# Will this change to a Trainium2 kernel pass its check?

The kernel runs 4 model parts in a row (moonenc, mixerb, ret350, qwenmoe) on the 8 cores of one Trainium2 chip. It is written with Tile and Bass and kept as a source tree under src/, which a build step joins into one file. The check builds it, runs it in the instruction-level simulator with the race detector on, and compares the outputs with a reference. The source before the change passes.

## The change

~~~diff
--- a/src/common/arena.py
+++ b/src/common/arena.py
@@ -5,7 +5,7 @@
 SMALL_MOONENC, SMALL_MIXERB, SMALL_RET350, SMALL_QWENMOE = 4608, 7168, 13824, 14336
 HAND = 19456
 WORK = 26752
-SPARE = WORK + 27 * 1024
+SPARE = WORK + 24192
 LAND = 60416
 LAND_MIXERB = LAND + 18944
 TABLES_RET350 = LAND + 22016
--- a/src/common/consts.py
+++ b/src/common/consts.py
@@ -9,11 +9,12 @@
         ("mv", [128, 8], F32),
     ]
 def build(nc, c):
+    nc.gpsimd.memset(c["minus_half"], -0.5)
     nc.gpsimd.memset(c["ones"], 1.0)
-    nc.gpsimd.memset(c["minus_half"], -0.5)
     nc.gpsimd.affine_select(
         c["ident"], c["ones"], pattern=[[-1, 128]], compare_op=ALU.is_equal, fill=0.0, base=0, channel_multiplier=1
     )
+def build_late(nc, c):
     nc.gpsimd.memset(c["pick"], 1.0)
     nc.gpsimd.affine_select(
         c["pick"], c["pick"], pattern=[[-1, 24], [0, 80]], compare_op=ALU.is_equal, fill=0.0, base=0, channel_multiplier=1
--- /dev/null
+++ b/src/common/warm.py
@@ -0,0 +1,8 @@
+def run(k, count, pair, half=1):
+    moving = k.c["ones"].unsqueeze(1).to_broadcast([128, 4, 128])
+    out = k.arena.bank(pair, half).rearrange("p (a b) -> p a b", a=4)
+    with k.tc.tile_critical(name="warm", done={(k.warm, 1): [k.c["ones"], k.arena.pairs[pair][:]]}):
+        for i in range(count):
+            mm = k.nc.tensor.matmul(out, k.c["ones"], moving, start=True, stop=True)
+        mm.then_inc(k.warm, 1)
+
--- a/src/mixerb/load.py
+++ b/src/mixerb/load.py
@@ -1,4 +1,4 @@
-from src.mixerb.config import OWN, TB, WIDTH
+from src.mixerb.config import OWN, WIDTH
 from src.moonenc.config import SEGMENTS
 def small(k, t):
     nc, ins = k.nc, k.ins
@@ -19,13 +19,14 @@
     for at, n, first in SEGMENTS:
         rows = ins["mixerb_w_tu0"][first : first + 8 * n, :].rearrange("(r t) f -> t r f", t=n)
         out.append((t["w_tu0"], t["w_tu0"][at : at + n], rows))
-    for at, n, first in SEGMENTS:
-        for b in range(TB):
-            cols = ins["mixerb_w_td0"][b * 128 : b * 128 + 128, first : first + 8 * n].rearrange("p (r t) -> p r t", t=n)
-            out.append((t["w_td0"], t["w_td0"][:, b, :, at : at + n], cols))
+    out.append((t["td_raw"], t["td_raw"], ins["mixerb_w_td0"].rearrange("(b p) n -> p b n", p=128)))
     out.append((t["w_c0up"], t["w_c0up"], ins["mixerb_w_c0up"].rearrange("(b p) n -> p b n", p=128)))
     return out
 def down(k, t):
     src = k.ins["mixerb_w_c0down"].rearrange("(b p) n -> p b n", p=128)
     return [(t["w_c0down"], t["w_c0down"][:, 6 * i : 6 * i + 6], src[:, 6 * i : 6 * i + 6]) for i in range(4)]
+def owner_order(k, t):
+    for at, n, first in SEGMENTS:
+        src = t["td_raw"][:, :, first : first + 8 * n].rearrange("p b (r t) -> p b r t", t=n)
+        k.nc.gpsimd.tensor_copy(t["w_td0"][:, :, :, at : at + n], src)
 
--- a/src/mixerb/plan.py
+++ b/src/mixerb/plan.py
@@ -35,6 +35,7 @@
     t = a.pack(arena.SMALL_MIXERB, arena.SMALL_RET350, SMALL)
     t |= a.pack(arena.HAND + 1664, arena.WORK, [("xm", [OWN, WIDTH], BF16), ("y1", [OWN, 1024], BF16)])
     t |= a.pack(arena.SLOT_C, arena.SLAB, WEIGHTS)
+    t |= a.pack(arena.SPARE + 5632, arena.LAND, [("td_raw", [128, TB, 8 * OWN], BF16)])
     t |= a.pack(arena.SLOT_A, arena.SLOT_B, [("w_c0down", [128, FB, WIDTH], BF16)])
     t |= a.pack(arena.WORK, arena.LAND, WORK)
     t |= a.pack(arena.LAND_MIXERB, arena.TABLES_RET350, LAND)
--- a/src/mixerb/run.py
+++ b/src/mixerb/run.py
@@ -3,6 +3,7 @@
 def prepare(k, t):
     k.nc.gpsimd.tensor_copy(t["gb32"][:, 0, :], t["g_c0"])
     k.nc.gpsimd.tensor_copy(t["gb32"][:, 1, :], t["b_c0"])
+    load.owner_order(k, t)
 def mix(k, t):
     rows.run(k, k.ticks[0], t)
     exchange.scatter(k, "rows", t["h_all"], t["hm"], "R p (S c) -> S p R c")
--- a/src/moonenc/load.py
+++ b/src/moonenc/load.py
@@ -1,9 +1,9 @@
 from concourse import bass
 from src.common.types import ALU
 from src.moonenc.config import HEAD, KB, SEGMENTS
-def tokens(k, engine, dst, name):
+def tokens(k, engine, pid, dst, name):
     for at, rows, first in SEGMENTS:
-        engine.dma_start(out=dst[at : at + rows, :], in_=k.ins[name][bass.ds(first + k.pid * rows, rows), :])
+        engine.dma_start(out=dst[at : at + rows, :], in_=k.ins[name][bass.ds(first + pid * rows, rows), :])
 def weights(k, w, i):
     out = []
     for n in ("w_k", "w_v", "w_q", "w_o", "w_up"):
@@ -24,7 +24,7 @@
         nc.vector.tensor_copy(c2[:, :, j], t["cos"])
     nc.vector.tensor_scalar(s2[:, :, 0], t["sin"], -1.0, None, op0=ALU.mult)
     nc.vector.tensor_copy(s2[:, :, 1], t["sin"])
-    nc.gpsimd.memset(t["qk"], 0.0)
-    nc.gpsimd.memset(t["qT"], 0.0)
-    nc.gpsimd.memset(t["v"].rearrange("p (h e) -> p h e", e=HEAD + 1)[:, :, HEAD], 1.0)
+    nc.vector.memset(t["qk"], 0.0)
+    nc.vector.memset(t["qT"], 0.0)
+    nc.vector.memset(t["v"].rearrange("p (h e) -> p h e", e=HEAD + 1)[:, :, HEAD], 1.0)
 
--- a/src/moonenc/normed.py
+++ b/src/moonenc/normed.py
@@ -1,18 +1,18 @@
 from src.common import norm, transposes
 from src.common.types import ALU
 from src.moonenc.config import EPS, KB, NB, OWN
-def run(k, s, t, gain):
+def run(k, s, t, x, gain):
     nc, a = k.nc, k.arena
     ps = a.bank16(0, 0)[0:KB, 0 : NB * OWN].rearrange("p (b t) -> p b t", t=OWN)
     done = {}
     with k.tc.tile_critical(name="normed", done=done):
-        norm.moments(k, s, [t["x"]], EPS, 0)
-        norm.apply(k, s, t["x"], t["h"], 1)
+        norm.moments(k, s, [x], EPS, 0)
+        norm.apply(k, s, x, t["h"], 1)
         nc.tensor.wait_ge(s.dve, 4)
         transposes.blocks(nc, ps, t["h"], k.c["ident"], KB).then_inc(s.pe, 1)
         nc.vector.wait_ge(s.pe, 1)
         nc.vector.tensor_tensor(t["hT"], ps, gain.unsqueeze(2).to_broadcast([KB, NB, OWN]), op=ALU.mult).then_inc(s.dve, 1)
-        done[s.dve, 5] = [t["x"], k.c["stats"], k.c["mv"], t["h"], t["hT"], t["gain"], a.pairs[0][:]]
+        done[s.dve, 5] = [x, k.c["stats"], k.c["mv"], t["h"], t["hT"], t["gain"], a.pairs[0][:]]
         done[s.pool, 1] = [k.c["mv"], k.c["minus_half"]]
         done[s.pe, 1] = [t["h"], k.c["ident"], a.pairs[0][:]]
 
--- a/src/moonenc/run.py
+++ b/src/moonenc/run.py
@@ -1,13 +1,19 @@
 from src.common import exchange
-from src.moonenc import attention, ffn, normed, output, qkv
-def project(k, t, w, i):
-    normed.run(k, k.ticks[0], t, t["gain"][:, 0, i, :])
+from src.moonenc import attention, ffn, load, normed, output, qkv
+def start(k, t):
+    normed.run(k, k.ticks[0], t, t["x16"], t["gain"][:, 0, 0, :])
+    load.tables(k, t)
+    k.nc.vector.tensor_copy(t["x"], t["x16"])
+def normed_rows(k, t, which, i):
+    normed.run(k, k.ticks[which], t, t["x"], t["gain"][:, which, i, :])
+def project(k, t, w):
     qkv.run(k, k.ticks[1], t, w)
+def send(k, t, w, i):
     exchange.gather(k, f"k{i}", w["k_all"], t["kT"], "R p f -> S p R f")
     exchange.gather(k, f"v{i}", w["v_all"], t["v"], "R (j i) e -> S (R i) j e", sizes={"i": 16})
 def finish(k, t, w, i, whole, to):
     attention.run(k, k.ticks[2], t, w)
     output.run(k, k.ticks[0], t, w)
-    normed.run(k, k.ticks[1], t, t["gain"][:, 1, i, :])
+    normed_rows(k, t, 1, i)
     ffn.run(k, k.ticks[2], t, w, i, whole, to)
 
--- a/src/ret350/load.py
+++ b/src/ret350/load.py
@@ -27,22 +27,20 @@
             at = bass.ds(half * 32 + 16 * u, 16)
             nc.vector.tensor_copy(dst[:, u], t[n + "_k"].rearrange("p (r g) -> p r g", g=64)[:, :, at])
     nc.vector.tensor_copy(t["ld"], t["ld16"])
-    nc.gpsimd.memset(t["foff"][:, 0:1], 0.0)
-    nc.gpsimd.memset(t["foff"][:, 1:2], 256.0)
-    off = t["foff"][:, bass.ds(half, 1)]
+    nc.gpsimd.iota(t["gap0"], pattern=[[16, 2], [32, 8], [1, 16]], base=0, channel_multiplier=0)
+    for g in range(4):
+        for f in range(2):
+            out = t["off0"][32 * g : 32 * g + 32, f, :]
+            nc.gpsimd.iota(out, pattern=[[-64, 4]], base=256 * f - 256 * (g % 2) - 32 * (g // 2), channel_multiplier=-1)
+    nc.vector.tensor_copy(t["gap1"], t["gap0"])
+    nc.vector.tensor_copy(t["off1"], t["off0"].rearrange("p f c -> p (f c)"))
+    nc.vector.tensor_copy(t["off"], t["off1"][:, bass.ds(half * 4, 4)])
     for c in range(4):
-        for g in range(4):
-            rows = slice(32 * g, 32 * g + 32)
-            for u in range(2):
-                out = t["gap0"][rows].rearrange("p (u r i) -> p u r i", u=2, i=16)[:, u]
-                first = 16 * u - 256 * (g % 2) - 32 * (g // 2) - 64 * c
-                nc.gpsimd.iota(out, pattern=[[32, 8], [1, 16]], base=first, channel_multiplier=-1)
-        fade = t["fade"][:, c, :]
-        nc.vector.tensor_copy(t["gap1"], t["gap0"])
+        fade, off = t["fade"][:, c, :], t["off"][:, c : c + 1]
         nc.vector.tensor_scalar(t["gap2"], t["gap1"], off, 0.0, op0=ALU.add, op1=ALU.max)
         nc.scalar.activation(fade, t["gap2"], ACT.Exp, scale=t["ld"])
-        nc.vector.tensor_scalar(t["gap2"], t["gap1"], off, 0.0, op0=ALU.add, op1=ALU.is_ge)
-        nc.vector.scalar_tensor_tensor(fade, t["gap2"], K_SCALE, fade, op0=ALU.mult, op1=ALU.mult)
+        nc.vector.tensor_scalar(t["gap3"], t["gap1"], off, 0.0, op0=ALU.add, op1=ALU.is_ge)
+        nc.vector.scalar_tensor_tensor(fade, t["gap3"], K_SCALE, fade, op0=ALU.mult, op1=ALU.mult)
     nc.gpsimd.memset(t["sel"], 0.0)
     by_row = k.c["ident"].rearrange("p (h f i) -> p f i h", h=4, f=2)
     with nc.allow_low_precision(reason="zeros and ones"):
--- a/src/ret350/plan.py
+++ b/src/ret350/plan.py
@@ -5,7 +5,9 @@
     ("rg16", [128, 2, NB], BF16),
     ("ld16", [128, 1], BF16),
     ("ld", [128, 1], F32),
-    ("foff", [128, 2], F32),
+    ("off0", [128, 2, 4], I32),
+    ("off1", [128, 8], F32),
+    ("off", [128, 4], F32),
     ("sel", [128, 2, OWN], BF16),
 ]
 SCRATCH = [
@@ -59,7 +61,8 @@
 def place(a):
     t = a.pack(arena.SMALL_RET350, arena.SMALL_QWENMOE, SMALL)
     t |= a.pack(arena.HAND + 5248, arena.WORK, [("y2", [OWN, WIDTH], BF16)])
-    t |= a.pack(arena.SPARE, arena.LAND, SCRATCH)
+    t |= a.pack(arena.SPARE, arena.SPARE + 5632, SCRATCH)
+    t["gap3"] = a.put("gap3", [128, Q], F32, arena.SPARE)
     t |= a.pack(arena.TABLES_RET350, arena.SLOT_A, TABLES)
     t |= a.pack(arena.SLOT_B, arena.SLOT_C, WEIGHTS)
     t |= a.pack(arena.SLOT_C, arena.SLAB, [("rw_up", [128, NB, FF], BF16)])
--- a/src/schedule.py
+++ b/src/schedule.py
@@ -1,4 +1,5 @@
-from src.common import arena, consts, exchange, stream, ticks
+from src.common import arena, consts, exchange, stream, ticks, warm
+from src.common.types import ACT
 from src.mixerb import load as mixerb_load
 from src.mixerb import plan as mixerb_plan
 from src.mixerb import run as mixerb
@@ -18,8 +19,7 @@
         self.tc, self.nc, self.ins, self.outs = tc, tc.nc, ins, outs
         self.arena = arena.Arena(self.nc)
         self.c = self.arena.pack(arena.CONST, arena.SMALL_MOONENC, consts.plan())
-        self.pid = self.nc.partition_id()
-        self.half = self.pid % 2
+        self.warm = tc.alloc_semaphore("warm")
         self.landed = {}
         self.ticks, self.ring = ticks.alloc(tc), stream.ring(tc)
         self.rows = exchange.rows_buffers(self.nc, {"y0": [80, 416], "y1": [80, 768], "y2": [64, 1024]})
@@ -35,23 +35,33 @@
         nc = k.nc
         l0, l1 = (moonenc_load.weights(k, w, i) for i, w in enumerate(layers))
         stream.issue(k, nc.scalar, l0[0:3], 0)
-        moonenc_load.tokens(k, nc.sync, me["x16"], "moonenc_x")
-        moonenc_load.tokens(k, nc.scalar, me["cos"], "moonenc_cos")
-        moonenc_load.tokens(k, nc.scalar, me["sin"], "moonenc_sin")
+        k.pid = nc.sync.partition_id()
+        moonenc_load.tokens(k, nc.sync, k.pid, me["x16"], "moonenc_x")
+        pid = nc.scalar.partition_id()
+        moonenc_load.tokens(k, nc.scalar, pid, me["cos"], "moonenc_cos")
+        moonenc_load.tokens(k, nc.scalar, pid, me["sin"], "moonenc_sin")
         moonenc_load.small(k, me)
         consts.build(nc, k.c)
-        moonenc_load.tables(k, me)
-        nc.vector.tensor_copy(me["x"], me["x16"])
-        moonenc.project(k, me, layers[0], 0)
+        nc.scalar.activation(k.c["minus_half"][:, 1:2], k.c["minus_half"][:, 0:1], ACT.Exp)
+        warm.run(k, 16, 3)
+        moonenc.start(k, me)
+        warm.run(k, 8, 3)
+        moonenc.project(k, me, layers[0])
+        moonenc.send(k, me, layers[0], 0)
+        consts.build_late(nc, k.c)
+        warm.run(k, 24, 3)
         stream.issue(k, nc.sync, l0[3:] + l1[0:3], 3, after="v0")
         mixerb_load.small(k, mx)
         ret350_load.small(k, rt)
         qwenmoe_load.small(k, qw)
         stream.issue(k, nc.sync, l1[3:], 9)
         moonenc.finish(k, me, layers[0], 0, me["x"], me["x"])
-        moonenc.project(k, me, layers[1], 1)
+        moonenc.normed_rows(k, me, 0, 1)
+        moonenc.project(k, me, layers[1])
+        moonenc.send(k, me, layers[1], 1)
         stream.issue(k, nc.sync, mixerb_load.weights(k, mx) + mixerb_load.down(k, mx)[0:3], 12, after="v1")
         mixerb.prepare(k, mx)
+        k.half = nc.vector.partition_id() % 2
         ret350_load.tables(k, rt)
         qwenmoe_load.tables(k, qw)
         moonenc.finish(k, me, layers[1], 1, mx["xm"], mx["xm"][:, 0:416])
@@ -61,10 +71,9 @@
         mixerb.mlp(k, mx)
         exchange.store_rows(k, "y0", mx["xm"][:, 0:416], k.outs[0])
         ret350.project(k, rt, mx["y1"])
-        stream.issue(k, nc.sync, ret350_load.weights(k, rt, ("w_up",)), 34, after="hr")
+        stream.issue(k, nc.sync, ret350_load.weights(k, rt, ("w_up", "w_down")), 34, after="hr")
         ret350.retain(k, rt)
-        stream.issue(k, nc.sync, ret350_load.weights(k, rt, ("w_down",)), 35, after="po")
-        stream.issue(k, nc.sync, qwenmoe_load.weights(k, qw), 36)
+        stream.issue(k, nc.sync, qwenmoe_load.weights(k, qw), 36, after="po")
         ret350.finish(k, rt, mx["y1"])
         exchange.store_rows(k, "y1", mx["y1"][:, 0:768], k.outs[1])
         qwenmoe_load.fold(k, qw)
~~~

## Review

The diff reorders the memsets in consts.build, and schedule.py now lets the scalar engine write column 1 of minus_half while the new warm.run multiplies ones. How wide are minus_half and ones in src/common/consts.py, which constants now wait for build_late, and what else writes them there?

~~~text
$ cat -n src/common/consts.py | sed -n '1,40p'
1	from src.common.types import ALU, BF16, F32
2	def plan():
3	    return [
4	        ("ident", [128, 128], BF16),
5	        ("ones", [128, 128], BF16),
6	        ("minus_half", [128, 8], F32),
7	        ("pick", [24, 24, 80], BF16),
8	        ("stats", [128, 24], F32),
9	        ("mv", [128, 8], F32),
10	    ]
11	def build(nc, c):
12	    nc.gpsimd.memset(c["ones"], 1.0)
13	    nc.gpsimd.memset(c["minus_half"], -0.5)
14	    nc.gpsimd.affine_select(
15	        c["ident"], c["ones"], pattern=[[-1, 128]], compare_op=ALU.is_equal, fill=0.0, base=0, channel_multiplier=1
16	    )
17	    nc.gpsimd.memset(c["pick"], 1.0)
18	    nc.gpsimd.affine_select(
19	        c["pick"], c["pick"], pattern=[[-1, 24], [0, 80]], compare_op=ALU.is_equal, fill=0.0, base=0, channel_multiplier=1
20	    )
~~~

minus_half is [128, 8] F32 and ones is [128, 128] BF16; lines 11-20 write both on gpsimd and build_late takes pick. The diff's exp of -0.5 would put about 0.61 in column 1. Where does src/ read minus_half, pick and ones, and where do partition_id, k.pid and k.half occur?

~~~text
$ grep -rnE 'minus_half|"pick"|"ones"|"mv"|partition_id|k\.pid|k\.half|self\.pid|self\.half' src
src/qwenmoe/output.py:5:    at = bass.ds((k.pid % 4) * COLS, COLS)
src/qwenmoe/project.py:21:            nc.tensor.matmul(ps, k.c["ones"][0:1, :], t["b_v"], start=True, stop=False)
src/qwenmoe/project.py:29:        done[s.pe, 4] = [*(t[n] for n in ("wf_k", "wf_q", "wf_v", "nk", "b_v")), k.c["ones"], *(a.pairs[i][:] for i in (1, 2, 3))]
src/qwenmoe/rows.py:23:        done[s.pool, 1] = [t["qss"], k.c["minus_half"]]
src/mixerb/tokens.py:21:                nc.tensor.matmul(out, bias, k.c["ones"][0:1, 0:CH], start=r % 4 == 0, stop=False, skip_group_check=True)
src/mixerb/tokens.py:33:        done[s.pe, 5] = [t["u"], t["w_td0"], t["b_td0"], k.c["ones"], *(p[:] for p in a.pairs[0:3])]
src/mixerb/rows.py:6:    xm, mv = t["xm"], k.c["mv"][0:OWN]
src/mixerb/rows.py:18:        done[s.pool, 1] = [k.c["mv"], k.c["minus_half"]]
src/mixerb/rows.py:19:        done[s.dve, 7] = [t["xm"], k.c["stats"], k.c["mv"], t["part"], t["hm"], t["g_t0"], t["b_t0"]]
src/mixerb/channels.py:25:        done[s.dve, 9] = [t["z_all"], t["xm"], x2, k.c["stats"], k.c["mv"], t["hm2"], t["hmT"], t["gb32"], a.pairs[0][:]]
src/mixerb/channels.py:27:        done[s.pool, 1] = [k.c["mv"], k.c["minus_half"]]
src/mixerb/channels.py:36:            nc.tensor.matmul(ps, t["b_c0up"], k.c["pick"][:, lo:hi, :], start=True, stop=False, skip_group_check=True)
src/mixerb/channels.py:49:            nc.tensor.matmul(out, k.c["ones"][0:1, 0:OWN], t["b_c0down"][:, cols], start=True, stop=False)
src/mixerb/channels.py:57:        done[s.pe, 4] = [t["hmT"], t["w_c0up"], t["b_c0up"], k.c["pick"]]
src/mixerb/channels.py:59:        done[s.pe, 6] = [t["mhid"], t["w_c0down"], t["b_c0down"], k.c["ones"], *(p[:] for p in a.pairs[1:4])]
src/schedule.py:21:        self.pid = self.nc.partition_id()
src/schedule.py:22:        self.half = self.pid % 2
src/ret350/mix.py:8:    mv = k.c["mv"]
src/ret350/mix.py:51:        done[s.pool, 1] = [mv, k.c["minus_half"]]
src/ret350/rows.py:21:        done[s.pool, 1] = [ss, k.c["minus_half"]]
src/ret350/head.py:64:        at = bass.ds(k.half * 32 + 16 * u, 16)
src/ret350/ffn.py:52:        done[s.pool, 1] = [ss, k.c["minus_half"]]
src/ret350/load.py:16:    half = k.half
src/common/norm.py:4:    stats, mv = k.c["stats"][rows], k.c["mv"][rows]
src/common/norm.py:14:    mv = k.c["mv"][rows_of(x)]
src/common/norm.py:18:    half = k.c["minus_half"][rows_of(x), 0 : x.shape[1]]
src/common/consts.py:5:        ("ones", [128, 128], BF16),
src/common/consts.py:6:        ("minus_half", [128, 8], F32),
src/common/consts.py:7:        ("pick", [24, 24, 80], BF16),
src/common/consts.py:9:        ("mv", [128, 8], F32),
src/common/consts.py:12:    nc.gpsimd.memset(c["ones"], 1.0)
src/common/consts.py:13:    nc.gpsimd.memset(c["minus_half"], -0.5)
src/common/consts.py:15:        c["ident"], c["ones"], pattern=[[-1, 128]], compare_op=ALU.is_equal, fill=0.0, base=0, channel_multiplier=1
src/common/consts.py:17:    nc.gpsimd.memset(c["pick"], 1.0)
src/common/consts.py:19:        c["pick"], c["pick"], pattern=[[-1, 24], [0, 80]], compare_op=ALU.is_equal, fill=0.0, base=0, channel_multiplier=1
src/moonenc/normed.py:15:        done[s.dve, 5] = [t["x"], k.c["stats"], k.c["mv"], t["h"], t["hT"], t["gain"], a.pairs[0][:]]
src/moonenc/normed.py:16:        done[s.pool, 1] = [k.c["mv"], k.c["minus_half"]]
src/moonenc/attention.py:36:        done[s.pe, 15] = [w["k_all"], w["v_all"], t["keys"], t["qT"], t["diag"], t["pT"], k.c["ones"], *(p[:] for p in a.pairs)]
src/moonenc/attention.py:63:            nc.tensor.matmul(out, k.c["ones"], t["diag"][:, c, :], start=False, stop=False, skip_group_check=True)
src/moonenc/attention.py:66:        mm = nc.tensor.matmul(out, k.c["ones"], rest, start=False, stop=True, skip_group_check=True)
(45 lines in all)
~~~

src/common/norm.py:18 slices minus_half from column 0 to x.shape[1], so a reader wider than one column would meet the exp result. Other open hazards: k.half loaded on vector, k.pid on sync, td_raw bytes, PSUM pair 3. How does norm.py raise to the power, and who supplies x?

~~~text
$ cat -n src/common/norm.py | sed -n '1,45p'
1	from src.common.types import ALU
2	def moments(k, s, parts, eps, dve):
3	    nc, n, rows = k.nc, len(parts), rows_of(parts[0])
4	    stats, mv = k.c["stats"][rows], k.c["mv"][rows]
5	    for i, part in enumerate(parts):
6	        nc.vector.bn_stats(stats[:, 6 * i : 6 * i + 6], part).then_inc(s.dve, 1)
7	    nc.vector.wait_ge(s.dve, dve + n)
8	    nc.vector.bn_aggr(mv[:, 0:2], stats[:, 0 : 6 * n]).then_inc(s.dve, 1)
9	    nc.vector.wait_ge(s.dve, dve + n + 1)
10	    nc.vector.tensor_scalar(mv[:, 2:3], mv[:, 1:2], eps, None, op0=ALU.add).then_inc(s.dve, 1)
11	    nc.gpsimd.wait_ge(s.dve, dve + n + 2)
12	    power(k, s, mv[:, 3:4], mv[:, 2:3])
13	def apply(k, s, x, h, pool):
14	    mv = k.c["mv"][rows_of(x)]
15	    k.nc.vector.wait_ge(s.pool, pool)
16	    k.nc.vector.tensor_scalar(h, x, mv[:, 0:1], mv[:, 3:4], op0=ALU.subtract, op1=ALU.mult).then_inc(s.dve, 1)
17	def power(k, s, out, x):
18	    half = k.c["minus_half"][rows_of(x), 0 : x.shape[1]]
19	    k.nc.gpsimd.tensor_tensor(out, x, half, op=ALU.pow).then_inc(s.pool, 1)
20	def rows_of(x):
21	    return slice(x.start_partition(), x.start_partition() + x.shape[0])
~~~

The printed grep lists src/ret350/mix.py:8 and 51 among the readers of mv and minus_half; norm.py lines 17-19, printed above, raise x on gpsimd to the power held in minus_half from column 0 to x.shape[1]. What width of mv does mix.py hand over for the power, and on which engine?

~~~text
$ cat -n src/ret350/mix.py | sed -n '1,58p'
1	from src.common import norm, transposes
2	from src.common.types import ACT, ALU
3	from src.ret350.config import EPS_LN, WIDTH
4	def run(k, s, t):
5	    nc, a = k.nc, k.arena
6	    mix = a.bank(3)
7	    outs = [a.bank(1), a.bank(2)]
8	    mv = k.c["mv"]
9	    done = {}
10	    with k.tc.tile_critical(name="ret_mix", done=done):
11	        for u in range(2):
12	            for c in range(4):
13	                mm = nc.tensor.matmul(mix[:, u, :], t["rp"][:, c, u * 128 : u * 128 + 128], t["vv"][:, c, :], start=c == 0, stop=c == 3)
14	            mm.then_inc(s.pe, 1)
15	        for u in range(2):
16	            nc.vector.wait_ge(s.pe, 1 + u)
17	            nc.vector.bn_stats(k.c["stats"][:, 6 * u : 6 * u + 6], mix[:, u, :]).then_inc(s.dve, 1)
18	        for u in range(2):
19	            nc.vector.wait_ge(s.dve, 1 + u)
20	            nc.vector.bn_aggr(mv[:, 4 * u : 4 * u + 2], k.c["stats"][:, 6 * u : 6 * u + 6]).then_inc(s.dve, 1)
21	        by_u = mv.rearrange("p (u f) -> p f u", f=4)
22	        nc.vector.wait_ge(s.dve, 4)
23	        nc.vector.tensor_scalar(by_u[:, 2, :], by_u[:, 1, :], EPS_LN, 4.0, op0=ALU.add, op1=ALU.mult).then_inc(s.dve, 1)
24	        nc.gpsimd.wait_ge(s.dve, 5)
25	        norm.power(k, s, by_u[:, 3, :], by_u[:, 2, :])
26	        for u in range(2):
27	            mean = mv[:, 4 * u : 4 * u + 1]
28	            nc.vector.scalar_tensor_tensor(t["m"][:, u, :], mix[:, u, :], mean, t["sg"][:, u, :], op0=ALU.subtract, op1=ALU.mult).then_inc(s.dve, 1)
29	        for u in range(2):
30	            ps = a.bank16(0, u)[:, 0:512].rearrange("p (j q) -> p j q", q=128)
31	            nc.tensor.wait_ge(s.dve, 6 + u)
32	            transposes.blocks(nc, ps, t["m"][:, u, :], k.c["ident"], 128).then_inc(s.pe, 1)
33	            nc.vector.wait_ge(s.pe, 3 + u)
34	            nc.vector.tensor_copy(t["mT"][:, :, u * 128 : u * 128 + 128], ps).then_inc(s.dve, 1)
35	        for u in range(2):
36	            nc.tensor.wait_ge(s.dve, 8 + u)
37	            for half in range(2):
38	                for j in range(4):
39	                    lhs, rhs = t["mT"][:, j, u * 128 : u * 128 + 128], t["rw_o"][:, j, half * 512 : half * 512 + 512]
40	                    mm = nc.tensor.matmul(outs[u][:, half, :], lhs, rhs, start=j == 0, stop=j == 3)
41	            mm.then_inc(s.pe, 1)
42	        for u in range(2):
43	            po = t["po"].rearrange("p (u h n) -> p u h n", u=2, h=2)[:, u]
44	            scale = mv[:, 4 * u + 3 : 4 * u + 4]
45	            nc.scalar.wait_ge(s.pe, 5 + u)
46	            nc.scalar.wait_ge(s.pool, 1)
47	            nc.scalar.activation(po[:, 0], outs[u][:, 0, :], ACT.Copy, scale=scale).then_inc(s.act, 1)
48	            nc.vector.wait_ge(s.pe, 5 + u)
49	            nc.vector.wait_ge(s.pool, 1)
50	            nc.vector.tensor_scalar(po[:, 1], outs[u][:, 1, :], scale, None, op0=ALU.mult).then_inc(s.dve, 1)
51	        done[s.pool, 1] = [mv, k.c["minus_half"]]
52	        done[s.act, 2] = [t["po"], mv, a.pairs[1][:], a.pairs[2][:]]
53	        done[s.pe, 6] = [t["rp"], t["vv"], t["m"], t["mT"], t["rw_o"], k.c["ident"], *(p[:] for p in a.pairs)]
54	        done[s.dve, 11] = [k.c["stats"], mv, t["m"], t["sg"], t["mT"], t["po"], *(p[:] for p in a.pairs)]
~~~

norm.py lines 17-19 use minus_half columns 0 to x.shape[1] as exponent, and mix.py lines 21-25 pass two columns, so column 1 would act as 0.61. Does src/common/arena.py show how put and pack place td_raw and gap3?

~~~text
$ cat -n src/common/arena.py | sed -n '1,60p'
1	import math
2	from src.common.types import BF16, BYTES, F32
3	SLAB = 207 * 1024
4	CONST = 0
5	SMALL_MOONENC, SMALL_MIXERB, SMALL_RET350, SMALL_QWENMOE = 4608, 7168, 13824, 14336
6	HAND = 19456
7	WORK = 26752
8	SPARE = WORK + 27 * 1024
9	LAND = 60416
10	LAND_MIXERB = LAND + 18944
11	TABLES_RET350 = LAND + 22016
12	SLOT_A = 90240
13	SLOT_B = SLOT_A + 37440
14	SLOT_C = SLOT_B + 37440
15	class Arena:
16	    def __init__(self, nc):
17	        self.nc = nc
18	        self.base = -(-nc.sbuf_base // 64) * 64
19	        nc.alloc_sbuf_tensor("slab", [128, (SLAB + 64) // 2], BF16)
20	        self.pairs = [nc.alloc_psum_tensor(f"pair{i}", [128, 1024], F32) for i in range(4)]
21	    def put(self, name, shape, dtype, offset):
22	        assert offset % 32 == 0, (name, offset)
23	        assert offset + math.prod(shape[1:]) * BYTES[dtype] <= SLAB, (name, offset)
24	        flat = self.nc.alloc_sbuf_tensor_at(
25	            name, [shape[0], math.prod(shape[1:])], dtype, offset=self.base + offset
26	        )
27	        return flat[:] if len(shape) == 2 else split(flat[:], shape[1:])
28	    def pack(self, base, limit, rows):
29	        out, at = {}, base
30	        for name, shape, dtype in rows:
31	            out[name] = self.put(name, shape, dtype, at)
32	            at += -(-math.prod(shape[1:]) * BYTES[dtype] // 32) * 32
33	        assert at <= limit, (base, at, limit)
34	        return out
35	    def bank(self, pair, half=None):
36	        t = self.pairs[pair]
37	        return split(t[:], [2, 512]) if half is None else t[:, half * 512 : half * 512 + 512]
38	    def bank16(self, pair, half):
39	        return self.bank(pair, half).bitcast(BF16)
40	def split(ap, dims):
41	    names = "abcdef"[: len(dims)]
42	    sizes = dict(zip(names, dims))
43	    return ap.rearrange(f"p ({' '.join(names)}) -> p {' '.join(names)}", **sizes)
~~~

Those lines of norm.py and mix.py settle the width question; the diff's warm.py uses a done map with count 1 on one semaphore three times, while src/common/norm.py raises its ticks by 1 and, in moments, waits at counts relative to the dve argument. Where does lib/concourse define tile_critical?

~~~text
$ grep -rnE 'def tile_critical|done\b.*sem|sem_clear|def alloc_semaphore|def partition_id' lib/concourse
(library or docs, not printed)
~~~

arena.py packs at fixed offsets and asserts the limit, and the look at the libraries leads to tile_critical at lib/concourse/tile_rust.pyi:849; how Tile treats overlapping tensors stays open. SPARE now equals 26752 + 24192 = 50944. Do the tiles of src/ret350/plan.py fit 512 bytes of SMALL and 5632 bytes of SCRATCH, and what does gap3 overlie?

~~~text
$ cat -n src/ret350/plan.py | sed -n '1,72p'
1	from src.common import arena
2	from src.common.types import BF16, F32, I32
3	from src.ret350.config import FB, FF, HALF, NB, OWN, Q, QK, TOKENS, V, WIDTH
4	SMALL = [
5	    ("rg16", [128, 2, NB], BF16),
6	    ("ld16", [128, 1], BF16),
7	    ("ld", [128, 1], F32),
8	    ("foff", [128, 2], F32),
9	    ("sel", [128, 2, OWN], BF16),
10	]
11	SCRATCH = [
12	    ("gap0", [128, Q], I32),
13	    ("gap1", [128, Q], F32),
14	    ("gap2", [128, Q], F32),
15	    ("trig", [128, 2, 4, HALF], BF16),
16	]
17	TABLES = [
18	    ("cos_k", [HALF, TOKENS], BF16),
19	    ("sin_k", [HALF, TOKENS], BF16),
20	    ("cos_q", [HALF, Q], BF16),
21	    ("sin_q", [HALF, Q], BF16),
22	    ("fade", [128, 4, Q], F32),
23	]
24	WEIGHTS = [
25	    ("rw_q", [128, NB, QK], BF16),
26	    ("rw_k", [128, NB, QK], BF16),
27	    ("rw_v", [128, NB, V], BF16),
28	    ("rw_g", [128, NB, V], BF16),
29	    ("rw_o", [128, 4, WIDTH], BF16),
30	]
31	ROWS = [
32	    ("hk", [128, NB, TOKENS], BF16),
33	    ("hq", [128, NB, Q], BF16),
34	]
35	WORK = [
36	    ("vv", [128, 4, V], BF16),
37	    ("th", [128, 2, V], F32),
38	    ("sg", [128, 2, V], BF16),
39	    ("rp", [128, 4, Q], BF16),
40	    ("rss", [OWN, 8], F32),
41	    ("hrT", [128, NB, OWN], BF16),
42	    ("q2", [128, 2, Q], BF16),
43	    ("k2", [128, 2, TOKENS], BF16),
44	]
45	TURN = [
46	    ("ta", [128, TOKENS], F32),
47	    ("tb", [128, TOKENS], F32),
48	]
49	LATE = [
50	    ("m", [128, 2, V], BF16),
51	    ("mT", [128, 4, Q], BF16),
52	    ("po", [128, 2 * WIDTH], BF16),
53	    ("rhid", [128, FB, OWN], BF16),
54	]
55	LAND = [
56	    ("hr_all", [128, 8, NB * OWN], BF16),
57	    ("po_all", [128, 2 * WIDTH], BF16),
58	]
59	def place(a):
60	    t = a.pack(arena.SMALL_RET350, arena.SMALL_QWENMOE, SMALL)
61	    t |= a.pack(arena.HAND + 5248, arena.WORK, [("y2", [OWN, WIDTH], BF16)])
62	    t |= a.pack(arena.SPARE, arena.LAND, SCRATCH)
63	    t |= a.pack(arena.TABLES_RET350, arena.SLOT_A, TABLES)
64	    t |= a.pack(arena.SLOT_B, arena.SLOT_C, WEIGHTS)
65	    t |= a.pack(arena.SLOT_C, arena.SLAB, [("rw_up", [128, NB, FF], BF16)])
66	    t |= a.pack(arena.SLOT_A, arena.SLOT_B, [("rw_down", [128, FB, WIDTH], BF16)])
67	    t |= a.pack(arena.WORK, arena.WORK + 12288, ROWS)
68	    t |= a.pack(arena.WORK, arena.WORK + 12288, LATE)
69	    turns = arena.LAND - 4096
70	    t |= a.pack(arena.WORK + 12288, turns, WORK) | a.pack(turns, arena.LAND, TURN)
71	    t |= a.pack(turns, arena.LAND, [("hr", [OWN, WIDTH], BF16), ("sq", [OWN, WIDTH], BF16)])
72	    t |= a.pack(arena.LAND, arena.LAND_MIXERB, LAND)
~~~

The look at the libraries pointed to lib/concourse/tile_rust.pyi:849 for tile_critical, which warm.py enters three times with the same count of 1. Do the lines there say how done counts are treated on reuse of a semaphore?

~~~text
$ cat -n lib/concourse/tile_rust.pyi | sed -n '845,920p'
(library or docs, not printed)
~~~

ret350/plan.py shows gap3 would overlie gap0 at SPARE; the stub at lib/concourse/tile_rust.pyi:849-855 gives only tile_critical's signature, so reuse of the warm semaphore stays open. The schedule hunk issues td_raw while moonenc layer 1 remains: do moonenc's tiles in src/moonenc/plan.py end before 50944 or reach td_raw's bytes from 56576?

~~~text
$ cat -n src/moonenc/plan.py | sed -n '1,60p'
1	from src.common import arena
2	from src.common.types import BF16, F32
3	from src.moonenc.config import CHUNKS, FB, FF, HEAD, HEADS, KB, NB, OWN, PAIRS, ROT, WIDTH
4	WEIGHTS = [
5	    ("w_q", [KB, NB, WIDTH], BF16),
6	    ("w_k", [KB, NB, WIDTH], BF16),
7	    ("w_v", [KB, NB, WIDTH], BF16),
8	    ("w_o", [KB, NB, WIDTH], BF16),
9	    ("w_up", [KB, NB, FF], BF16),
10	    ("w_down", [128, FB, WIDTH], BF16),
11	]
12	SMALL = [
13	    ("cos", [OWN, ROT // 2], BF16),
14	    ("sin", [OWN, ROT // 2], BF16),
15	    ("turn_c", [OWN, ROT], F32),
16	    ("turn_s", [OWN, ROT], F32),
17	    ("gain", [KB, 2, 2, NB], BF16),
18	    ("b_up", [FB, 2, 128], BF16),
19	    ("b_down", [1, 2, WIDTH], BF16),
20	]
21	HAND = [
22	    ("x", [OWN, WIDTH], F32),
23	]
24	WORK = [
25	    ("x16", [OWN, WIDTH], BF16),
26	    ("h", [OWN, WIDTH], BF16),
27	    ("hT", [KB, NB, OWN], BF16),
28	    ("qk", [OWN, 2, HEADS, 64], BF16),
29	    ("t1", [OWN, HEADS, ROT], F32),
30	    ("t2", [OWN, HEADS, ROT], F32),
31	    ("qT", [128, PAIRS, 2 * OWN], BF16),
32	    ("kT", [128, PAIRS * OWN], BF16),
33	    ("v", [OWN, HEADS * (HEAD + 1)], BF16),
34	    ("keys", [128, CHUNKS, PAIRS, 128], BF16),
35	    ("nmax", [128, 8], F32),
36	    ("diag", [128, 5, 128], BF16),
37	    ("pT", [128, CHUNKS, HEADS * OWN], BF16),
38	    ("rsum", [OWN, HEADS], F32),
39	    ("hid", [128, FB, OWN], BF16),
40	]
41	LAND = [
42	    ("k_all", [128, 8, PAIRS * OWN], BF16),
43	    ("v_all", [128, CHUNKS, HEADS * (HEAD + 1)], BF16),
44	]
45	def place(a):
46	    t = a.pack(arena.SMALL_MOONENC, arena.SMALL_MIXERB, SMALL)
47	    t |= a.pack(arena.HAND, arena.WORK, HAND)
48	    t |= a.pack(arena.WORK, arena.SPARE, WORK)
49	    layers = []
50	    for i, slot in enumerate((arena.SLOT_A, arena.SLOT_B)):
51	        w = a.pack(slot, slot + 37440, [(f"{n}{i}", s, d) for n, s, d in WEIGHTS])
52	        land = a.pack(arena.LAND + i * 9472, arena.LAND_MIXERB, [(f"{n}{i}", s, d) for n, s, d in LAND])
53	        layers.append({n[:-1]: ap for n, ap in (w | land).items()})
54	    return t, layers
~~~

src/moonenc/plan.py line 48 bounds moonenc's WORK by SPARE, now 50944, so td_raw starts above it; whether the sum fits needs the config values. Which sizes do the config files give, who passes wider x to norm.power, and where does po_all, the product of mix.py's po, go next?

~~~text
$ grep -rnE '^[A-Z][A-Z0-9_, ]* = [^\[]|po_all|norm\.power|\["po"\]' src
src/qwenmoe/config.py:1:TOKENS = 256
src/qwenmoe/config.py:2:WIDTH = 2048
src/qwenmoe/config.py:3:HALF_WIDTH = 1024
src/qwenmoe/config.py:4:OWN = 32
src/qwenmoe/config.py:5:HEADS = 2
src/qwenmoe/config.py:6:HEAD = 128
src/qwenmoe/config.py:7:ROT = 64
src/qwenmoe/config.py:8:COLS = 256
src/qwenmoe/config.py:9:NB = 8
src/qwenmoe/config.py:10:EPS = 1e-06
src/qwenmoe/config.py:11:SCALE = 0.088388348
src/qwenmoe/config.py:12:MASK = -(2.0**100)
src/qwenmoe/config.py:14:SPLIT = {"qwenmoe_" + n: (None, _ALL) for n in ("w_q", "w_k", "w_v", "w_o")}
src/qwenmoe/rows.py:15:        norm.power(k, s, ss[:, 2:3], ss[:, 1:2])
src/mixerb/config.py:1:TOKENS = 640
src/mixerb/config.py:2:WIDTH = 768
src/mixerb/config.py:3:FIRST = 416
src/mixerb/config.py:4:OWN = 80
src/mixerb/config.py:5:CH = 96
src/mixerb/config.py:6:TF = 384
src/mixerb/config.py:7:TB = 3
src/mixerb/config.py:8:FF = 3072
src/mixerb/config.py:9:FB = 24
src/mixerb/config.py:10:NB = 6
src/mixerb/config.py:11:EPS = 1e-06
src/mixerb/config.py:13:SPLIT = {}
src/schedule.py:32:    landing = [w[n] for w in layers for n in ("k_all", "v_all")] + [mx["h_all"], mx["z_all"], rt["hr_all"], rt["po_all"]]
src/ret350/mix.py:25:        norm.power(k, s, by_u[:, 3, :], by_u[:, 2, :])
src/ret350/mix.py:43:            po = t["po"].rearrange("p (u h n) -> p u h n", u=2, h=2)[:, u]
src/ret350/mix.py:52:        done[s.act, 2] = [t["po"], mv, a.pairs[1][:], a.pairs[2][:]]
src/ret350/mix.py:54:        done[s.dve, 11] = [k.c["stats"], mv, t["m"], t["sg"], t["mT"], t["po"], *(p[:] for p in a.pairs)]
src/ret350/config.py:1:TOKENS = 512
src/ret350/config.py:2:WIDTH = 1024
src/ret350/config.py:3:FIRST = 768
src/ret350/config.py:4:OWN = 64
src/ret350/config.py:5:QK = 256
src/ret350/config.py:6:HALF = 128
src/ret350/config.py:7:V = 512
src/ret350/config.py:8:Q = 256
src/ret350/config.py:9:NB = 8
(96 lines in all)
~~~

The truncated grep gave mixerb TB 3 and OWN 80, so td_raw takes 3 x 640 x 2 = 3840 bytes, the space from 56576 to 60416; it did not reach po_all's reader. The diff merges w_up and w_down under after="hr" and keeps 34 and 36. What queue, semaphore slot and wait does src/common/stream.py give each transfer?

~~~text
$ cat -n src/common/stream.py | sed -n '1,50p'
1	from concourse import mybir
2	RING = 12
3	def ring(tc):
4	    return [tc.alloc_semaphore(f"ring{i}") for i in range(RING)]
5	def issue(k, engine, loads, first, after=None):
6	    for i, (whole, part, src) in enumerate(loads, first):
7	        sem = k.ring[i % RING]
8	        with k.tc.tile_critical(name=f"load{i}", done={(sem, 16): [whole]}) as section:
9	            engine.dma_start(out=part, in_=src).then_inc(sem, 16)
10	        if after is not None and i == first:
11	            sync = mybir.DependencyInfo(mybir.DependencyClass.Sync, mybir.DependencyReason.DATA)
12	            k.tc.add_manual_dep(section, k.landed[after].ins.name, sync, reason="the exchange goes first")
~~~

stream.py lines 7-9 show each load as a section with done count 16 on a ring of 12 semaphores; how Tile treats reuse is still open there and for warm. The grep listed src/ret350/ffn.py:52 as a reader of minus_half after mix.py. Does this file add the po sum to the residual, or normalise it so that mix.py's scale would cancel?

~~~text
$ cat -n src/ret350/ffn.py | sed -n '1,60p'
1	from src.common import norm
2	from src.common.types import ACT, ALU
3	from src.ret350 import rows
4	from src.ret350.config import EPS_RMS, FB, NB, OWN
5	def run(k, s, t, y1):
6	    nc, a = k.nc, k.arena
7	    x2, ss = a.bank(3)[0:OWN], t["rss"]
8	    done = {}
9	    with k.tc.tile_critical(name="ret_ffn", done=done):
10	        for half in range(2):
11	            x = y1[0:OWN, half * 512 : half * 512 + 512]
12	            nc.tensor.matmul(x2[:, half, :], k.c["ident"][0:OWN, 0:OWN], x, start=True, stop=False, skip_group_check=True)
13	        for u in range(2):
14	            for half in range(2):
15	                part = t["po_all"][:, u * 1024 + half * 512 : u * 1024 + half * 512 + 512]
16	                mm = nc.tensor.matmul(x2[:, half, :], t["sel"][:, u, :], part, start=False, stop=u == 1, skip_group_check=True)
17	        mm.then_inc(s.pe, 1)
18	        nc.scalar.wait_ge(s.pe, 1)
19	        sq = t["sq"].rearrange("p (h n) -> p h n", h=2)
20	        nc.scalar.activation(sq, x2, ACT.Square, scale=1 / 32, accum_out=ss[:, 0:1]).then_inc(s.act, 1)
21	        nc.vector.wait_ge(s.act, 1)
22	        nc.vector.tensor_scalar(ss[:, 2:3], ss[:, 0:1], EPS_RMS, None, op0=ALU.add).then_inc(s.dve, 1)
23	        nc.gpsimd.wait_ge(s.dve, 1)
24	        norm.power(k, s, ss[:, 3:4], ss[:, 2:3])
25	        nc.vector.wait_ge(s.pool, 1)
26	        for half in range(2):
27	            hr = t["hr"][:, half * 512 : half * 512 + 512]
28	            nc.vector.tensor_scalar(hr, x2[:, half, :], ss[:, 3:4], None, op0=ALU.mult).then_inc(s.dve, 1)
29	        nc.tensor.wait_ge(s.dve, 3)
30	        rows.flip(k, s, t, 1, (0, 0), 1)
31	        nc.tensor.wait_ge(s.dve, 5)
32	        for g in range(2):
33	            ps = a.bank(1, g)
34	            for m in range(8 * g, 8 * g + 8):
35	                out = ps[:, (m % 8) * OWN : (m % 8) * OWN + OWN]
36	                for b in range(NB):
37	                    lhs = t["rw_up"][:, b, m * 128 : m * 128 + 128]
38	                    mm = nc.tensor.matmul(out, lhs, t["hrT"][:, b, :], start=m % 8 == 0 and b == 0, stop=b == NB - 1, skip_group_check=True)
39	            mm.then_inc(s.pe, 1)
40	            nc.scalar.wait_ge(s.pe, 4 + g)
41	            ps = ps.rearrange("p (m t) -> p m t", t=OWN)
42	            nc.scalar.activation(t["rhid"][:, 8 * g : 8 * g + 8, :], ps, ACT.Gelu_apprx_tanh).then_inc(s.act, 1)
43	        for half in range(2):
44	            cols = slice(half * 512, half * 512 + 512)
45	            for m in range(FB):
46	                if half == 0 and m % 8 == 0:
47	                    nc.tensor.wait_ge(s.act, 2 + m // 8)
48	                mm = nc.tensor.matmul(x2[:, half, :], t["rhid"][:, m, :], t["rw_down"][:, m, cols], start=False, stop=m == FB - 1, skip_group_check=True)
49	            mm.then_inc(s.pe, 1)
50	            nc.vector.wait_ge(s.pe, 6 + half)
51	            nc.vector.tensor_copy(t["y2"][:, cols], x2[:, half, :]).then_inc(s.dve, 1)
52	        done[s.pool, 1] = [ss, k.c["minus_half"]]
53	        done[s.act, 3] = [t["sq"], ss, t["rhid"], a.pairs[1][:], a.pairs[3][:]]
54	        done[s.pe, 7] = [y1, *(t[n] for n in ("sel", "po_all", "hr", "hrT", "rw_up", "rhid", "rw_down")), k.c["ident"], *(a.pairs[i][:] for i in (0, 1, 3))]
55	        done[s.dve, 7] = [ss, t["hr"], t["hrT"], t["rg16"], t["y2"], a.pairs[0][:], a.pairs[3][:]]
~~~

src/ret350/ffn.py lines 10-16 add po_all to the residual in x2, and lines 50-51 write y2 from that unnormalised sum, so the scale error of mix.py does not cancel. Still open are the reuse of the warm semaphore, pair 3 bank use, the engine of k.half and k.pid, and the ring. Does the check fail on values?

## Verdict

1. The change makes the scalar engine write exp(-0.5), about 0.61, into minus_half[:,1:2]. Before, consts.py line 13 left -0.5 in its eight columns.
2. norm.py lines 17-19 take exponent columns 0 to x.shape[1]. Line 12 and ffn.py line 24 pass one column, so column 0 stays right. mix.py lines 21-25 pass by_u[:, 2, :], two columns: u=1 gets 4(var+eps) to the power 0.61 instead of -0.5. Ordering cannot repair it, since nothing printed rewrites column 1.
3. mix.py lines 44-50 multiply the u=1 half of po by that scale. ffn.py lines 10-16 add po_all to y1 in x2, and lines 50-51 copy x2 to y2; the residual is not renormalised, so the error reaches the output. The base is positive, so NaN is unlikely.
4. Memory: SPARE is 50944. SCRATCH takes 3 x 256 x 4 + 2 x 4 x 128 x 2 = 5120 of 5632 bytes; td_raw takes 3 x 640 x 2 = 3840 from 56576, ending at 60416, and does not meet SCRATCH. moonenc's WORK is asserted below SPARE; its sum was not worked from printed sizes. gap3 overlies gap0; in the diff gap0's last reader and gap3's writer are both vector instructions, in that order.
5. Open: repeated warm counts, pair 3, the register engines of k.pid and k.half, and the ring; they weigh less than step 2.

Forecast: wrong values.

## The check

~~~text
tile_stack_moonenc_mixerb_ret350_qwenmoe.py: 43 modules, 1481 lines
Relative error of output 0 in the simulator: 4.083e-03
Relative error of output 1 in the simulator: 4.950e-03
Relative error of output 2 in the simulator: 2.109e+03
Relative error of output 3 in the simulator: 2.368e+03
E   AssertionError: relative error 2.108846e+03 > 2e-2 in output 2
E   assert 2108.8460973313713 < 0.02
1 failed
~~~

## Finding the cause

The check answered that values fail: outputs 2 and 3 are off by 2.1e+03 and 2.4e+03 while 0 and 1 pass, which matches mix.py's two-column power. A different column of minus_half could take the exp. What is the widest x that any call of power in src/ hands over?

~~~text
$ grep -rnE 'power\(|ALU\.pow|op=ALU\.pow|minus_half' src
src/qwenmoe/rows.py:15:        norm.power(k, s, ss[:, 2:3], ss[:, 1:2])
src/qwenmoe/rows.py:23:        done[s.pool, 1] = [t["qss"], k.c["minus_half"]]
src/mixerb/rows.py:18:        done[s.pool, 1] = [k.c["mv"], k.c["minus_half"]]
src/mixerb/channels.py:27:        done[s.pool, 1] = [k.c["mv"], k.c["minus_half"]]
src/schedule.py:45:        nc.scalar.activation(k.c["minus_half"][:, 1:2], k.c["minus_half"][:, 0:1], ACT.Exp)
src/ret350/mix.py:25:        norm.power(k, s, by_u[:, 3, :], by_u[:, 2, :])
src/ret350/mix.py:51:        done[s.pool, 1] = [mv, k.c["minus_half"]]
src/ret350/rows.py:15:        norm.power(k, s, ss[:, 3:4], ss[:, 2:3])
src/ret350/rows.py:21:        done[s.pool, 1] = [ss, k.c["minus_half"]]
src/ret350/ffn.py:24:        norm.power(k, s, ss[:, 3:4], ss[:, 2:3])
src/ret350/ffn.py:52:        done[s.pool, 1] = [ss, k.c["minus_half"]]
src/common/norm.py:12:    power(k, s, mv[:, 3:4], mv[:, 2:3])
src/common/norm.py:17:def power(k, s, out, x):
src/common/norm.py:18:    half = k.c["minus_half"][rows_of(x), 0 : x.shape[1]]
src/common/norm.py:19:    k.nc.gpsimd.tensor_tensor(out, x, half, op=ALU.pow).then_inc(s.pool, 1)
src/common/consts.py:6:        ("minus_half", [128, 8], F32),
src/common/consts.py:12:    nc.gpsimd.memset(c["minus_half"], -0.5)
src/moonenc/normed.py:16:        done[s.pool, 1] = [k.c["mv"], k.c["minus_half"]]
~~~

The grep over src/ answers that every power call passes one column, apart from src/ret350/mix.py:25 with two, so columns 2 to 7 of minus_half are read by no power call. Moving the exp's output to column 7 keeps the early Exp on the scalar engine. Do outputs 2 and 3 then agree with the reference?

The check names relative errors of 2.108846e+03 in output 2 and 2.368e+03 in output 3. The change added src/schedule.py line 45, an Exp whose output overwrites minus_half[:, 1:2] after the memset of -0.5 in src/common/consts.py line 12. src/common/norm.py lines 18-19 use columns 0 to x.shape[1] as exponent, and src/ret350/mix.py line 25 passes two columns. The second takes exp(-0.5), about 0.61, as its exponent, so half u=1 of po has a wrong scale. src/ret350/ffn.py lines 10-16 and 50-51 carry it into y2. The other power calls in the grep pass one column. Outputs 0 and 1, which do not come from that scale, stay within tolerance.

~~~diff
--- a/src/schedule.py
+++ b/src/schedule.py
@@ -42,7 +42,7 @@
         moonenc_load.tokens(k, nc.scalar, pid, me["sin"], "moonenc_sin")
         moonenc_load.small(k, me)
         consts.build(nc, k.c)
-        nc.scalar.activation(k.c["minus_half"][:, 1:2], k.c["minus_half"][:, 0:1], ACT.Exp)
+        nc.scalar.activation(k.c["minus_half"][:, 7:8], k.c["minus_half"][:, 0:1], ACT.Exp)
         warm.run(k, 16, 3)
         moonenc.start(k, me)
         warm.run(k, 8, 3)
~~~

The kernel likely builds and runs as before, and outputs 2 and 3 fall below the 2e-2 limit, because both exponent columns that mix.py uses are -0.5 again. Outputs 0 and 1 likely stay at 4.083e-03 and 4.950e-03.

~~~text
tile_stack_moonenc_mixerb_ret350_qwenmoe.py: 43 modules, 1481 lines
Relative error of output 0 in the simulator: 4.083e-03
Relative error of output 1 in the simulator: 4.950e-03
Relative error of output 2 in the simulator: 7.362e-03
Relative error of output 3 in the simulator: 8.137e-03
1 passed
~~~

## Why

The change added an Exp in src/schedule.py line 45 that wrote exp(-0.5), about 0.61, into column 1 of minus_half, which src/common/consts.py had filled with -0.5. norm.power in src/common/norm.py lines 17-19 takes one exponent column for each column of x, starting at column 0. src/ret350/mix.py line 25 passes two columns, so the scale of the half u=1 of po, used in lines 42-50, got the wrong exponent. Outputs 2 and 3 were off by 2.109e+03 and 2.368e+03. With only the Exp's destination moved to column 7, they came to 7.362e-03 and 8.137e-03, and the check passed. In these runs the kernel passed when both minus_half columns that mix.py uses as exponents held -0.5, and failed when the Exp had overwritten one.

Read before the verdict: src/common/consts.py:1-40, src/common/norm.py:1-45, src/ret350/mix.py:1-58, src/common/arena.py:1-60, src/ret350/plan.py:1-72, lib/concourse/tile_rust.pyi:845-920, src/moonenc/plan.py:1-60, src/common/stream.py:1-50, src/ret350/ffn.py:1-60.
